# Will this change to a Trainium2 kernel pass its check?

The kernel runs 3 model parts in a row (bertl, olmo1, exaone) on the 8 cores of one Trainium2 chip. It is written with Tile and Bass and kept as a source tree under src/, which a build step joins into one file. The check builds it, runs it in the instruction-level simulator with the race detector on, and compares the outputs with a reference. The source before the change passes.

## The change

~~~diff
--- a/src/bertl/close.py
+++ b/src/bertl/close.py
@@ -1,21 +1,24 @@
 from src.bertl.config import EPS, VECTORS, group, pieces
 from src.common import rows, shares, vectors
-from src.common.order import after, end
-def run(k, name):
-    nc, t, g = k.nc, k.t, group(name)
-    ve, pe = k.ve[3], k.pe[3]
-    bank, sbank = (k.bank[i] for i in ((0, 1) if name == "A" else (3, 4)))
-    z, y0, tmp = (t[f"b_{n}{name}"] for n in ("z", "y0", "st"))
-    got = [t[f"b_g{p}"] for p in pieces(name)]
+from src.common.order import end
+BANKS = {"A": (0, 1), "B": (6, 4)}
+def add(k, name):
+    nc, t, g, pe = k.nc, k.t, group(name), k.pe[3]
+    bank, got = k.bank[BANKS[name][0]], [t[f"b_g{p}"] for p in pieces(name)]
     with k.section(f"b_close{name}") as ends:
         nc.tensor.matmul(bank[:, 0 : g.width], t["ident"][:], t[f"b_x1{name}"][:], start=True, stop=False, skip_group_check=True)
         vectors.add(k, bank, t[f"b_vec{name}"][:, VECTORS.index("b_down"), :], g.parts, g.width)
         pe.up(shares.add(k, bank, g.tok, range(g.parts), g.width, got, begun=True)[1])
-        after(nc.vector, pe)
+        end(ends, pe, bank, *got, t["ident"], t["sel16"], t[f"b_x1{name}"], t[f"b_vec{name}"], t[f"sel{g.parts}"])
+def norm(k, name):
+    t, g, ve = k.t, group(name), k.ve[3]
+    bank, sbank = (k.bank[i] for i in BANKS[name])
+    z, y0, tmp = (t[f"b_{n}{name}"] for n in ("z", "y0", "st"))
+    with k.section(f"b_norm_m{name}") as ends:
         rowz = bank[:, 0 : g.width]
         mean, rstd = rows.stats(k, rowz, g, tmp[:], sbank, EPS)
         rows.apply(k, y0[:], rowz, mean, rstd, t[f"b_g_m{name}"][:], t[f"b_b_m{name}"][:], z[:])
         end(ends, ve, z, y0, tmp, bank, sbank, t[f"b_g_m{name}"], t[f"b_b_m{name}"], t["eps5"])
-        end(ends, pe, *got, t["ident"], t["sel16"], t[g.mean], t[f"b_x1{name}"], t[f"b_vec{name}"], t[f"sel{g.parts}"])
+        end(ends, k.pe[3], t[g.mean])
         end(ends, k.po[2], t["half"])
 
--- a/src/bertl/ffn.py
+++ b/src/bertl/ffn.py
@@ -1,29 +1,31 @@
-from src.bertl.config import group, pieces
+from src.bertl.config import group
 from src.common import shares
 from src.common.base import ACT, P
 from src.common.order import end
-def up(k, name):
+def up(k, name, half):
     nc, t, g = k.nc, k.t, group(name)
     made, done = k.pe[0], k.ac[0]
-    hid, xg, n, blocks = t[f"b_hid{name}"], t[f"b_xg{name}"], 8 * g.tok, g.width // P
-    tiles = [(q * blocks + b, b * P + q * g.tok) for b in range(blocks) for q in range(g.parts)]
-    with k.section(f"b_up{name}") as ends:
+    hid, xg, blocks = t[f"b_hid{name}"], t[f"b_xg{name}{half}"], g.width // P
+    tiles = [(q * blocks + b, (b * g.parts + q) * 32) for b in range(blocks) for q in range(g.parts)]
+    with k.section(f"b_up{name}{half}") as ends:
         for j in range(4):
+            bank = k.bank[j][:, 0:256]
             for i, (kt, at) in enumerate(tiles):
-                ins = nc.tensor.matmul(k.bank[j][:, 0:n], t["b_wup"][:, kt, j::4], xg[:, :, at : at + g.tok], start=i == 0, stop=i == len(tiles) - 1)
+                ins = nc.tensor.matmul(bank, t["b_wup"][:, kt, j::4], xg[:, :, at : at + 32], start=i == 0, stop=i == len(tiles) - 1)
                 if not i and not j:
                     k.pe[1].up(ins)
             made.up(ins)
             nc.scalar.wait_ge(made.sem, j + 1)
-            done.up(nc.scalar.activation(shares.by_piece(hid[:, j, :], g.tok // 16), shares.by_core(k.bank[j][:, 0:n], g.tok // 16), ACT.Gelu_apprx_tanh, bias=t["b_bup"][:, j : j + 1], scale=1.0))
+            done.up(nc.scalar.activation(shares.by_piece(hid[:, j, 256 * half : 256 * half + 256], 2), shares.by_core(bank, 2), ACT.Gelu_apprx_tanh, bias=t["b_bup"][:, j : j + 1], scale=1.0))
         end(ends, done, hid, t["b_bup"], *k.bank[0:4])
         end(ends, made, xg, t["b_wup"])
 def down(k, name, lo, hi):
-    t, g, jobs = k.t, group(name), []
+    t, jobs = k.t, []
     hid = t[f"b_hid{name}"]
-    for h, p in list(enumerate(pieces(name)))[lo:hi]:
+    for n in range(lo, hi):
+        h, c = n // 2, n % 2 * 512
         xs = [hid[:, j, h * P : h * P + P] for j in range(4)]
-        jobs += [(t[f"b_s{p}"], slice(c, c + 512), xs, [t["b_wdn"][:, j, c : c + 512] for j in range(4)]) for c in (0, 512)]
+        jobs.append((t[f"b_s{name}{h}"], slice(c, c + 512), xs, [t["b_wdn"][:, j, c : c + 512] for j in range(4)]))
     banks = [k.bank[i] for i in ((4, 5, 6, 7) if name == "A" else (3, 4, 7))]
     shares.make(k, f"b_down{name}{lo}", jobs, (t["b_wdn"], hid), banks, by_act=name == "B")
 
--- a/src/bertl/out.py
+++ b/src/bertl/out.py
@@ -40,9 +40,10 @@
         end(ends, k.po[2], t["half"])
 def flip(k, name, g):
     t, ve = k.t, k.ve[3]
-    flips, out = [k.bank[i] for i in BANKS[name][2:]], t[f"b_x1t{name}"]
+    flips, outs = [k.bank[i] for i in BANKS[name][2:]], [t[f"b_x1t{name}{h}"] for h in range(g.tok // 32)]
     with k.section(f"b_flip{name}") as ends:
-        rows.flip(k, out, t[f"b_x1{name}"][:], flips, g.width)
-        end(ends, ve, out, *flips)
+        for out, at in zip(outs, rows.flip(k, outs, t[f"b_x1{name}"][:], flips, g.width)):
+            end(ends, ve, out, at=at)
+        end(ends, ve, *flips)
         end(ends, k.pe[3], t[f"b_x1{name}"], t["ident"])
 
--- a/src/bertl/plan.py
+++ b/src/bertl/plan.py
@@ -29,9 +29,8 @@
             (f"b_st{n}", 98 * KB + (0 if a else 64), (P, 12), F32, "b_out", "o_out"),
             (f"b_y0{n}", 204 * KB + (0 if a else 1024), (P, g.width), BF, "b_close", "o_out"),
         ]
-    for n, at, to in (("A", 94 * KB + 512, 51), ("B", 95 * KB + 512, 59)):
-        width = 512 if n == "A" else 256
-        rows += [(f"b_x1t{n}", at, (P, width), BF, "b_out", "b_up"), (f"b_xg{n}", to * KB, (P, 8, width), BF, "b_out", "b_down")]
+    for i, n in enumerate(("A0", "A1", "B0")):
+        rows += [(f"b_x1t{n}", 94 * KB + 512 * (i + 1), (P, 256), BF, "b_out", "b_up"), (f"b_xg{n}", (51 + 4 * i) * KB, (P, 8, 256), BF, "b_out", "b_down")]
     for i, n in enumerate((*pieces("A"), *pieces("B"))):
         rows += [(f"b_{x}{n}", (at + 2 * i) * KB, (P, 1024), BF, "b_attend", last) for x, at, last in (("s", 69, "o_enter"), ("g", 81, "o_out" if n in pieces("B") else "b_close"))]
     return rows
--- a/src/common/rows.py
+++ b/src/common/rows.py
@@ -38,7 +38,7 @@
         ve.up(nc.vector.tensor_scalar(out, scratch, rstd, None, ALU.mult))
     else:
         ve.up(nc.vector.scalar_tensor_tensor(out, scratch, rstd, bias, ALU.mult, ALU.add))
-def flip(k, out, src, banks, width, step=1):
+def flip(k, outs, src, banks, width, step=1):
     nc, t, ve, pe = k.nc, k.t, k.ve[3], k.pe[3]
     n = width // len(banks)
     after(nc.tensor, ve)
@@ -49,7 +49,14 @@
             block = src[:, b::step] if step > 1 else src[:, b * 128 : b * 128 + 128]
             ins = nc.tensor.transpose(to[:, j * 128 : j * 128 + 128], block, t["ident"][:])
         pe.up(ins)
-    for i, bank in enumerate(banks):
-        nc.vector.wait_ge(pe.sem, pe.n - len(banks) + 1 + i)
-        ve.up(nc.vector.tensor_copy(out[:, i * n : i * n + n], bank[:].bitcast(src.dtype)[:, 0:n]))
+    made = []
+    for j, out in enumerate(outs):
+        for i, bank in enumerate(banks):
+            if not j:
+                nc.vector.wait_ge(pe.sem, pe.n - len(banks) + 1 + i)
+            have = bank[:].bitcast(src.dtype)[:, 0:n].rearrange("p (x h i) -> p h x i", h=len(outs), i=32)[:, j]
+            m = n // len(outs)
+            ve.up(nc.vector.tensor_copy(out[:, i * m : i * m + m].rearrange("p (x i) -> p x i", i=32), have))
+        made.append(ve.n)
+    return made
 
--- a/src/olmo1/attend.py
+++ b/src/olmo1/attend.py
@@ -16,10 +16,10 @@
         k.nc.tensor.wait_ge(*soft.copied_at(u))
     for h in range(2):
         for j in range(i + 1):
-            ins = k.nc.tensor.matmul(po[:, h, i % 2 * P : i % 2 * P + P], k.t["o_v"][:, j, h * P : (h + 1) * P], k.t["o_pT"][:, i % 2, h, j * P : (j + 1) * P], start=j == 0, stop=j == i, skip_group_check=True)
+            ins = k.nc.tensor.matmul(po[:, h, i % 2 * P : i % 2 * P + P], k.t["o_v"][:, j, h * P : (h + 1) * P], k.t[f"o_pT{i // 2}"][:, i % 2, h, j * P : (j + 1) * P], start=j == 0, stop=j == i, skip_group_check=True)
     count.up(ins)
 def copy(k, soft, u, i):
-    soft.copy(u, k.t["o_pT"][:, i % 2, :, 0 : (i + 1) * P].rearrange("p h (j c) -> p h j c", c=P))
+    soft.copy(u, k.t[f"o_pT{i // 2}"][:, i % 2, :, 0 : (i + 1) * P].rearrange("p h (j c) -> p h j c", c=P))
 def scale(k, g, po, count):
     for h in range(2):
         count.up(k.nc.vector.tensor_tensor(by_piece(k.t[f"o_mixT{g}"][:, h, :], 2), by_core(po[:, h, :], 2), by_core(k.t["o_r"][:, h, :], 2), ALU.mult))
@@ -79,8 +79,8 @@
         soft.expo(1)
         nc.scalar.wait_ge(mixed.sem, 2)
         kept.up(nc.scalar.copy(t["o_r"][:], ro))
-        end(ends, made, t["o_ng"], *(t[f"o_raw{n}"] for n in "qkv"), t["swap"], bank[3])
-        end(ends, mixed, t["o_qk0"], t["o_qk1"], t["o_v"], t["o_p"], t["o_pT"], t["o_inv"], t["ident"], t["causal"])
+        end(ends, made, t["o_ng0"], t["o_ng1"], *(t[f"o_raw{n}"] for n in "qkv"), t["swap"], bank[3])
+        end(ends, mixed, t["o_qk0"], t["o_qk1"], t["o_v"], t["o_p"], t["o_pT0"], t["o_inv"], t["ident"], t["causal"])
         end(ends, soft.exped, *bank[0:2], t["o_sm"])
         end(ends, soft.copied, bank[4])
         end(ends, soft.recip, t["o_sm"])
@@ -94,7 +94,7 @@
         for v in range(2):
             ins = qkv.values(k, 1, v, k.bank[7])
         made.up(ins)
-        end(ends, made, t["o_ng"], *(t[f"o_raw{n}"] for n in "qkv"), k.bank[5], k.bank[7])
+        end(ends, made, t["o_ng1"], *(t[f"o_raw{n}"] for n in "qkv"), k.bank[5], k.bank[7])
 def second(k):
     nc, t, bank = k.nc, k.t, k.bank
     made, raw, turned = k.pe[3], k.ac[3], k.ve[4]
@@ -135,7 +135,7 @@
             soft.turn(0, wait=False)
             copy(k, soft, 0, self.i)
             end(ends, soft.flipped, t["o_p"], t["ident"])
-            end(ends, soft.copied, t["o_pT"], k.bank[self.to])
+            end(ends, soft.copied, t["o_pT1"], k.bank[self.to])
     def mix(self):
         k, t, nc = self.k, self.k.t, self.k.nc
         mixed, kept, scaled = k.pe[2], k.ac[1], k.ve[3]
@@ -151,7 +151,7 @@
                 end(ends, kept, k.bank[2])
                 end(ends, mixed, t["o_inv"], t["ident"])
             mix(k, None, 0, self.i, self.po, mixed)
-            end(ends, mixed, t["o_v"], t["o_pT"], k.bank[6])
+            end(ends, mixed, t["o_v"], t["o_pT1"], k.bank[6])
             if last:
                 nc.vector.wait_ge(kept.sem, 1)
                 nc.vector.wait_ge(mixed.sem, 2)
--- a/src/olmo1/enter.py
+++ b/src/olmo1/enter.py
@@ -15,8 +15,10 @@
 def flip(k):
     t, ve = k.t, k.ve[3]
     with k.section("o_enter_flip") as ends:
-        rows.flip(k, t["o_nt"], t["o_n0"][:], [k.bank[5], k.bank[6]], 512, step=4)
-        end(ends, ve, t["o_nt"], k.bank[5], k.bank[6])
+        outs = [t["o_nt0"], t["o_nt1"]]
+        for out, at in zip(outs, rows.flip(k, outs, t["o_n0"][:], [k.bank[5], k.bank[6]], 512, step=4)):
+            end(ends, ve, out, at=at)
+        end(ends, ve, k.bank[5], k.bank[6])
         end(ends, k.pe[3], t["ident"], t["o_n0"])
 def residual(k):
     nc, t = k.nc, k.t
--- a/src/olmo1/out.py
+++ b/src/olmo1/out.py
@@ -1,7 +1,7 @@
 from src.common import rows, shares, vectors
 from src.common.order import after, end
 from src.olmo1.config import EPS, G
-BANKS = {"A": (0, 1, 2, 5), "B": (6, 4, 7, 5)}
+BANKS = {"A": (0, 1, 2, 4), "B": (6, 4, 7, 5)}
 def project(k, name):
     t, jobs, mix = k.t, [], k.t[f"o_mixT{'AB'.index(name)}"]
     for h in range(2):
@@ -17,7 +17,7 @@
         made.up(shares.add(k, bank, G.tok, range(4), G.width, got, begun=True)[1])
         end(ends, made, bank, t["ident"], t["sel16"], t[f"o_yd{name}"], *got)
 def spread(k):
-    vectors.spread(k, "o_spread", [(k.t["o_gm"], k.t["o_vec"], k.t["o_vec"][:], G.parts)], (7,))
+    vectors.spread(k, "o_spread", [(k.t["o_gm"], k.t["o_vec"], k.t["o_vec"][:], G.parts)], (6,))
 def norm(k, name):
     nc, t = k.nc, k.t
     ve, kept = k.ve[3], k.ac[3]
@@ -36,7 +36,7 @@
     t, ve = k.t, k.ve[3]
     flips, out = [k.bank[i] for i in BANKS[name][2:]], t[f"o_ht{name}"]
     with k.section(f"o_flip{name}") as ends:
-        rows.flip(k, out, t[f"o_h2{name}"][:], flips, 512, step=4)
+        rows.flip(k, [out], t[f"o_h2{name}"][:], flips, 512, step=4)
         end(ends, ve, out, *flips)
         end(ends, k.pe[3], t[f"o_h2{name}"], t["ident"])
 
--- a/src/olmo1/plan.py
+++ b/src/olmo1/plan.py
@@ -6,12 +6,12 @@
     rows += [(f"o_cs{i}", (9 + i) * KB, (P, 4, P), BF, "start", "o_enter") for i in range(2)]
     rows += [("vec_a", 11 * KB, (P, 4, 4), BF, "start", "b_flip"), ("cols", 205 * KB + 512, (P, 16), F32, "b_flip", "b_down")]
     rows += [("o_cst", 194 * KB, (P, 2, 512), BF, "o_enter", "o_qkv")]
-    rows += [("o_n0", 96 * KB, (P, 512), BF, "b_close", "o_enter"), ("o_nt", 97 * KB, (P, 512), BF, "b_close", "o_enter")]
-    rows += [("o_ng", 175 * KB, (P, 8, 512), BF, "o_enter", "o_qkv")]
+    rows += [("o_n0", 96 * KB, (P, 512), BF, "b_close", "o_enter"), *((f"o_nt{i}", 97 * KB + 512 * i, (P, 256), BF, "b_close", "o_enter") for i in range(2))]
+    rows += [(f"o_ng{i}", (175 + 4 * i) * KB, (P, 8, 256), BF, "o_enter", "o_qkv") for i in range(2)]
     rows += [("o_rope", 77 * KB, (P, 4, 2, 256), BF, "o_qkv", "o_attend")]
     rows += [(f"o_qk{h}", (188 + 2 * h) * KB, (P, 2, 512), BF, "o_qkv", "o_attend") for h in range(2)]
     rows += [("o_v", 192 * KB, (P, 4, 256), BF, "o_qkv", "o_attend")]
-    rows += [("o_p", 184 * KB, (P, 2, 2, 512), BF, "o_attend", "o_attend"), ("o_pT", 163 * KB, (P, 2, 2, 512), BF, "o_attend", "o_attend")]
+    rows += [("o_p", 184 * KB, (P, 2, 2, 512), BF, "o_attend", "o_attend"), ("o_pT0", 163 * KB, (P, 2, 2, 512), BF, "o_attend", "o_attend"), ("o_pT1", 139 * KB, (P, 2, 2, 512), BF, "o_out", "o_out")]
     rows += [(f"o_mixT{i}", (198 + i) * KB, (P, 2, 256), BF, "o_attend", "o_out") for i in range(2)]
     rows += [("o_r", 201 * KB, (P, 2, 256), BF, "o_attend", "o_attend")]
     rows += [("o_sm", 205 * KB + 704, (P, 2, 4), F32, "o_attend", "o_attend"), ("o_inv", 205 * KB + 736, (P, 2, 2), BF, "o_attend", "o_attend")]
--- a/src/olmo1/qkv.py
+++ b/src/olmo1/qkv.py
@@ -1,16 +1,16 @@
 from src.common.base import ACT, ALU, P
 from src.olmo1.config import SCALE
-TILES = [(4 * q + b, b * 128 + q * 64) for b in range(4) for q in range(2)]
+TILES = [(4 * q + b, b * 64 + q * 32) for b in range(4) for q in range(2)]
 def project(k, g, h, bank):
     for i, n in enumerate("qk"):
         for j, (kt, at) in enumerate(TILES):
-            w, x = k.t[f"o_raw{n}"][:, kt, 128 * h : 128 * h + 128], k.t["o_ng"][:, :, at + 32 * g : at + 32 * g + 32]
+            w, x = k.t[f"o_raw{n}"][:, kt, 128 * h : 128 * h + 128], k.t[f"o_ng{g}"][:, :, at : at + 32]
             ins = k.nc.tensor.matmul(bank[:, 256 * i : 256 * i + 256], w, x, start=not i and not j, stop=j == 7, skip_group_check=True)
     return ins
 def values(k, g, v, bank):
     for j, (kt, at) in enumerate(TILES):
         for r in range(4):
-            x = k.t["o_ng"][:, 4 * v + r, at + 32 * g : at + 32 * g + 32]
+            x = k.t[f"o_ng{g}"][:, 4 * v + r, at : at + 32]
             to = bank[32 * r : 32 * r + 32, v * 256 : v * 256 + 256]
             ins = k.nc.tensor.matmul(to, x, k.t["o_rawv"][:, kt, :], start=not v and not j, stop=j == 7, skip_group_check=True)
     return ins
--- a/src/schedule.py
+++ b/src/schedule.py
@@ -35,7 +35,7 @@
     bridge(k, 7, 14)
     b_flip.run(k)
     out, got = ({n: [t[f"b_{x}{p}"] for p in pieces(n)] for n in "AB"} for x in "sg")
-    with meeting(k, [*got["A"], *got["B"], t["b_xgA"], t["b_xgB"]], sems=4) as m:
+    with meeting(k, [*got["A"], *got["B"], *(t[f"b_xg{c}"] for c in ("A0", "A1", "B0"))], sems=5) as m:
         b_attend.run(k)
         b_out.project(k, "A")
         scatter(m, 0, got["A"], out["A"])
@@ -44,93 +44,100 @@
         o_tables.columns(k)
         b_out.spread(k, ("g_a", "b_a"))
         b_out.residual(k)
-        e_loads.past(k, "k", 0, 2, gate=(k.pe[0], 1))
         bridge(k, 5, 8)
         b_out.add(k, "A")
         b_out.norm(k, "A", A)
         b_out.add(k, "B")
         b_out.flip(k, "A", A)
-        gather(m, 2, t["b_xgA"][:], t["b_x1tA"][:])
+        for i in range(2):
+            gather(m, 2 + i, t[f"b_xgA{i}"][:], t[f"b_x1tA{i}"][:])
         b_out.norm(k, "B", B)
         b_out.flip(k, "B", B)
-        gather(m, 3, t["b_xgB"][:], t["b_x1tB"][:])
+        gather(m, 4, t["b_xgB0"][:], t["b_x1tB0"][:])
     b_out.spread(k, ("g_m", "b_m"))
     o_fold.run(k, "q")
     bridge(k, 3, 6)
     o_loads.projections(k, "kv", gate=(k.pe[1], 1))
-    e_loads.past(k, "k", 2, 3)
-    with meeting(k, [*got["A"], *got["B"], t["o_ng"]], sems=4) as m:
-        b_ffn.up(k, "A")
-        for i in (0, 2):
-            b_ffn.down(k, "A", i, i + 2)
-            scatter(m, i // 2, got["A"][i : i + 2], out["A"][i : i + 2])
-        b_ffn.up(k, "B")
-        o_fold.run(k, "k")
+    e_loads.past(k, "k", 0, 3)
+    with meeting(k, [*got["A"], t["o_ng0"], t["o_ng1"]], sems=4) as m:
+        b_ffn.up(k, "A", 0)
+        b_ffn.up(k, "A", 1)
+        for i in range(2):
+            b_ffn.down(k, "A", 4 * i, 4 * i + 4)
+            scatter(m, i, got["A"][2 * i : 2 * i + 2], out["A"][2 * i : 2 * i + 2])
+        b_ffn.up(k, "B", 0)
         o_loads.output(k, gate=(k.pe[3], 1))
-        e_loads.past(k, "k", 3, 4)
-        b_close.run(k, "A")
+        o_loads.hidden(k, "g", (0,))
+        b_close.add(k, "A")
         b_ffn.down(k, "B", 0, 1)
+        b_close.norm(k, "A")
+        b_ffn.down(k, "B", 1, 3)
         o_enter.norm(k)
-        b_ffn.down(k, "B", 1, 2)
+        b_ffn.down(k, "B", 3, 4)
         o_enter.flip(k)
-        gather(m, 3, t["o_ng"][:], t["o_nt"][:])
-        scatter(m, 2, got["B"], out["B"])
+        for i in range(2):
+            gather(m, 2 + i, t[f"o_ng{i}"][:], t[f"o_nt{i}"][:])
+    o_fold.run(k, "k")
     o_fold.run(k, "v")
     o_tables.run(k)
     o_enter.residual(k)
-    bridge(k, 7, 24)
+    bridge(k, 7, 16)
 def olmo1(k):
     t = k.t
     o_loads.gain(k)
-    o_loads.hidden(k, "g", range(6), gate=(k.pe[3], 1))
+    o_loads.hidden(k, "g", range(1, 8), gate=(k.pe[3], 1))
     out, got = ({n: [t[f"o_{x}{n}{h}"] for h in range(2)] for n in "AB"} for x in "sg")
     late = {i: o_attend.Late(k, i) for i in (2, 3)}
-    with meeting(k, [*got["A"], *got["B"], t["o_hgA"]], sems=3) as m:
+    share, late_share = ([t[f"b_{x}{p}"] for p in pieces("B")] for x in "sg")
+    with meeting(k, [*got["A"], *got["B"], t["o_hgA"], *late_share], sems=4) as m:
+        scatter(m, 3, late_share, share)
         o_attend.first(k)
         o_out.project(k, "A")
         scatter(m, 0, got["A"], out["A"])
         o_attend.rest(k)
-        e_keys.run(k, 0, 2)
-        o_attend.second(k)
-        e_keys.run(k, 2, 4)
-        late[2].score()
         o_out.spread(k)
-        o_loads.hidden(k, "g", (6, 7), gate=(k.pe[1], 1))
+        e_keys.run(k, 0, 4)
+        e_loads.past(k, "k", 3, 4, gate=(k.pe[1], 1))
         o_out.add(k, "A")
         o_out.norm(k, "A")
         o_out.flip(k, "A")
         gather(m, 2, t["o_hgA"][:], t["o_htA"][:])
-        late[2].turn()
-        b_close.run(k, "B")
-        e_keys.run(k, 4, 6)
-        late[2].mix()
-        e_keys.run(k, 6, 8)
-        late[3].score()
+        b_close.add(k, "B")
+        b_close.norm(k, "B")
+        o_attend.second(k)
+        e_keys.run(k, 4, 8, by_act=True)
         o_loads.hidden(k, "u", range(8), gate=(k.pe[0], 1))
         o_loads.down(k, 2, 8)
         o_ffn.gates(k, 0, 1)
+        late[2].score()
+        o_ffn.gates(k, 1, 3)
+        late[2].turn()
+        late[3].score()
+        o_ffn.gates(k, 3, 4)
+        late[2].mix()
         late[3].turn()
-        o_ffn.gates(k, 1, 2)
+        o_ffn.gates(k, 4, 5)
         late[3].mix()
-        o_ffn.gates(k, 2, 3)
+        o_ffn.gates(k, 5, 6)
         o_out.project(k, "B")
         scatter(m, 1, got["B"], out["B"])
     y0 = {n: k.nc.dram_tensor(f"y0{n}", [8, 128, g.width], BF) for n, g in GROUPS}
-    o_ffn.gates(k, 3, 7)
+    o_ffn.gates(k, 6, 8)
     e_attend.clear(k)
+    o_ffn.ups(k, 0, 3)
     o_out.add(k, "B")
     o_loads.down(k, 0, 2)
     e_loads.queries(k)
     e_loads.past(k, "v", 0, 4)
     with meeting(k, [t["o_hgB"], *y0.values()]) as m:
-        o_ffn.gates(k, 7, 8)
+        o_ffn.ups(k, 3, 4)
         o_out.norm(k, "B")
-        o_ffn.ups(k, 0, 2)
+        o_ffn.ups(k, 4, 6)
         o_out.flip(k, "B")
         gather(m, 0, t["o_hgB"][:], t["o_htB"][:])
         for i, n in enumerate("AB"):
             gather(m, 1 + i, y0[n][:, :, :], t[f"b_y0{n}"][:])
-        o_ffn.ups(k, 2, 8)
+        o_ffn.ups(k, 6, 8)
     store_y0(k, y0)
 def shares_of(k, name):
     return ([[k.t[f"o_d{x}{name}{h}{i}"] for h in range(2)] for i in range(3)] for x in "sg")
@@ -182,30 +189,31 @@
     e_out.add_norm(k, "a", True)
     o_ffn.gate_up(k, "B", 13, 14)
     e_out.flip(k)
-    o_ffn.gate_up(k, "B", 14, 15)
+    o_ffn.gate_up(k, "B", 14, 16)
     e_ffn.run(k)
-    o_ffn.gate_up(k, "B", 15, 16)
     send, recv = shares_of(k, "B")
     with meeting(k, [*sum(recv, []), t["e_parts1"], t["o_allA"], *(t[f"o_allB{i}"] for i in range(3))], sems=8) as m:
+        o_ffn.down(k, "B", 0)
+        scatter(m, 0, recv[0], send[0])
+        send_rows(k, m, 4)
+        store_rows(k, "A")
+        o_ffn.down(k, "B", 1)
+        scatter(m, 1, recv[1], send[1])
         e_out.partial(k, "m", [f"e_wd{i}" for i in range(4)], "e_hid")
         gather_rows(m, 3, t["e_parts1"][:], t["e_part"][:])
-        send_rows(k, m, 4)
-        store_rows(k, "A")
-        o_ffn.down(k, "B", 0)
-        scatter(m, 0, recv[0], send[0])
-        e_out.total(k, "m", "e_parts1")
-        o_ffn.down(k, "B", 1)
-        scatter(m, 1, recv[1], send[1])
-        e_out.add_norm(k, "m", False)
         o_close.run(k, "B", (0,))
+        send_rows(k, m, 5, 0)
+        store_rows(k, "B", 0)
         o_ffn.down(k, "B", 2)
         scatter(m, 2, recv[2], send[2])
+        o_close.run(k, "B", (1,))
+        send_rows(k, m, 6, 1)
+        store_rows(k, "B", 1)
+        e_out.total(k, "m", "e_parts1")
+        e_out.add_norm(k, "m", False)
+        o_close.run(k, "B", (2,))
+        send_rows(k, m, 7, 2)
         for q in range(4):
             k.stores.put(k.outs[2][:, q * 512 : q * 512 + 512], t["e_xb"][32 * q : 32 * q + 16, :])
-        send_rows(k, m, 5, 0)
-        store_rows(k, "B", 0)
-        for i in (1, 2):
-            o_close.run(k, "B", (i,))
-            send_rows(k, m, 5 + i, i)
-            store_rows(k, "B", i)
+        store_rows(k, "B", 2)
 
~~~

## Review

The diff moves olmo1 attend work, renames o_pT into o_pT0 and o_pT1, and changes BANKS in src/olmo1/out.py. This read, reached from the attend.py hunks, asks which banks and tiles first uses.

~~~text
$ cat -n src/olmo1/attend.py | sed -n '1,80p'
1	from src.common.base import ACT, ALU, P
2	from src.common.order import after, end
3	from src.common.shares import by_core, by_piece
4	from src.common.softmax import Softmax
5	from src.olmo1 import qkv
6	def score(k, soft, u, i):
7	    nc, t = k.nc, k.t
8	    lo, m = i * P, (i + 1) * P
9	    for h in range(2):
10	        to, qk = soft.head(u, h), t[f"o_qk{h}"]
11	        nc.tensor.matmul(to, qk[:, 0, lo:m], qk[:, 1, 0:m], start=True, stop=False)
12	        ins = nc.tensor.matmul(to[:, lo:m], t["ident"][:], t["causal"][:], start=False, stop=True)
13	    soft.scored.up(ins)
14	def mix(k, soft, u, i, po, count):
15	    if soft:
16	        k.nc.tensor.wait_ge(*soft.copied_at(u))
17	    for h in range(2):
18	        for j in range(i + 1):
19	            ins = k.nc.tensor.matmul(po[:, h, i % 2 * P : i % 2 * P + P], k.t["o_v"][:, j, h * P : (h + 1) * P], k.t["o_pT"][:, i % 2, h, j * P : (j + 1) * P], start=j == 0, stop=j == i, skip_group_check=True)
20	    count.up(ins)
21	def copy(k, soft, u, i):
22	    soft.copy(u, k.t["o_pT"][:, i % 2, :, 0 : (i + 1) * P].rearrange("p h (j c) -> p h j c", c=P))
23	def scale(k, g, po, count):
24	    for h in range(2):
25	        count.up(k.nc.vector.tensor_tensor(by_piece(k.t[f"o_mixT{g}"][:, h, :], 2), by_core(po[:, h, :], 2), by_core(k.t["o_r"][:, h, :], 2), ALU.mult))
26	def first(k):
27	    nc, t, bank = k.nc, k.t, k.bank
28	    scores = [bank[u][:, 0 : 256 * (u + 1)].rearrange("p (h m) -> p h m", h=2) for u in range(2)]
29	    soft = Softmax(k, lambda u: (u + 1) * P, lambda u: scores[u : u + 1], [bank[4], bank[4]], t["o_p"], t["o_sm"], t["o_inv"])
30	    made, mixed = k.pe[3], k.pe[2]
31	    raw, kept = k.ac[3], k.ac[1]
32	    turned, scaled = k.ve[4], k.ve[3]
33	    po, ro = (bank[i][:].rearrange("p (h c) -> p h c", h=2) for i in (6, 2))
34	    with k.section("o_first") as ends:
35	        for h in range(2):
36	            made.up(qkv.project(k, 0, h, bank[h]))
37	        nc.tensor.wait_ge(raw.sem, 3)
38	        made.up(qkv.swap(k, bank[0], 0))
39	        qkv.values(k, 0, 0, bank[2])
40	        nc.tensor.wait_ge(raw.sem, 5)
41	        made.up(qkv.swap(k, bank[1], 1))
42	        made.up(qkv.values(k, 0, 1, bank[2]))
43	        made.up(qkv.project(k, 1, 0, bank[3]))
44	        nc.tensor.wait_ge(turned.sem, 6)
45	        score(k, soft, 0, 0)
46	        score(k, soft, 1, 1)
47	        soft.turn(0)
48	        mix(k, soft, 0, 0, po, mixed)
49	        nc.tensor.wait_ge(*soft.copied_at(0))
50	        soft.turn(1)
51	        nc.tensor.wait_ge(soft.recip.sem, 2)
52	        nc.tensor.wait_ge(raw.sem, 6)
53	        for h in range(2):
54	            for u in range(2):
55	                ins = soft.spread(ro[:, h, u * P : (u + 1) * P], u, h)
56	        mixed.up(ins)
57	        mix(k, soft, 1, 1, po, mixed)
58	        for h in range(2):
59	            nc.vector.wait_ge(raw.sem, 3 + 2 * h)
60	            if h:
61	                after(nc.vector, turned)
62	            qkv.turn(k, 0, h, bank[h], h, turned, (made.sem, 3 + h))
63	        soft.best(0)
64	        soft.best(1)
65	        for u in range(2):
66	            soft.inverse(u)
67	            copy(k, soft, u, u)
68	        nc.vector.wait_ge(kept.sem, 1)
69	        nc.vector.wait_ge(mixed.sem, 3)
70	        scale(k, 0, po, scaled)
71	        raw.up(nc.scalar.activation(t["junk"][:], t["half"][:], ACT.Exp))
72	        end(ends, raw, t["junk"], t["half"])
73	        for h in range(2):
74	            nc.scalar.wait_ge(made.sem, 1 + h)
75	            qkv.keep(k, bank[h], h, raw)
76	        nc.scalar.wait_ge(made.sem, 5)
77	        raw.up(nc.scalar.copy(t["o_v"][:, 0:2, :], bank[2][:].rearrange("p (t c) -> p t c", t=2)))
78	        soft.expo(0)
79	        soft.expo(1)
80	        nc.scalar.wait_ge(mixed.sem, 2)
~~~

The diff alone shows only parts of rest, second and Late. This read of the remainder of src/olmo1/attend.py asks which banks they hold and which counter each end names.

~~~text
$ cat -n src/olmo1/attend.py | sed -n '81,160p'
81	        kept.up(nc.scalar.copy(t["o_r"][:], ro))
82	        end(ends, made, t["o_ng"], *(t[f"o_raw{n}"] for n in "qkv"), t["swap"], bank[3])
83	        end(ends, mixed, t["o_qk0"], t["o_qk1"], t["o_v"], t["o_p"], t["o_pT"], t["o_inv"], t["ident"], t["causal"])
84	        end(ends, soft.exped, *bank[0:2], t["o_sm"])
85	        end(ends, soft.copied, bank[4])
86	        end(ends, soft.recip, t["o_sm"])
87	        end(ends, kept, bank[2])
88	        end(ends, turned, t["o_rope"], t["o_cst"])
89	        end(ends, scaled, t["o_mixT0"], t["o_r"], bank[6])
90	def rest(k):
91	    t, made = k.t, k.pe[3]
92	    with k.section("o_rest") as ends:
93	        made.up(qkv.project(k, 1, 1, k.bank[5]))
94	        for v in range(2):
95	            ins = qkv.values(k, 1, v, k.bank[7])
96	        made.up(ins)
97	        end(ends, made, t["o_ng"], *(t[f"o_raw{n}"] for n in "qkv"), k.bank[5], k.bank[7])
98	def second(k):
99	    nc, t, bank = k.nc, k.t, k.bank
100	    made, raw, turned = k.pe[3], k.ac[3], k.ve[4]
101	    with k.section("o_second") as ends:
102	        for h in range(2):
103	            qkv.keep(k, bank[3 + 2 * h], h, raw)
104	            after(nc.tensor, raw)
105	            made.up(qkv.swap(k, bank[3 + 2 * h], h))
106	        raw.up(nc.scalar.copy(t["o_v"][:, 2:4, :], bank[7][:].rearrange("p (t c) -> p t c", t=2)))
107	        for h in range(2):
108	            nc.vector.wait_ge(raw.sem, 2 + 2 * h)
109	            if h:
110	                after(nc.vector, turned)
111	            qkv.turn(k, 1, h, bank[3 + 2 * h], h, turned, (made.sem, 1 + h))
112	        end(ends, made, t["swap"])
113	        end(ends, raw, t["o_v"], bank[7])
114	        end(ends, turned, t["o_rope"], t["o_cst"], t["o_qk0"], t["o_qk1"], bank[3], bank[5])
115	class Late:
116	    def __init__(self, k, i):
117	        self.k, self.i = k, i
118	        self.a, self.b, self.to = ((3, 5, 4), (3, 5, 7))[i - 2]
119	        scores = [k.bank[j][:, 0 : (i + 1) * P].unsqueeze(1) for j in (self.a, self.b)]
120	        self.soft = Softmax(k, lambda u: (i + 1) * P, lambda u: scores, [k.bank[self.to]], k.t["o_p"], k.t["o_sm"], k.t["o_inv"][:, i - 2 : i - 1, :])
121	        self.po, self.ro = (k.bank[j][:].rearrange("p (h c) -> p h c", h=2) for j in (6, 2))
122	    def score(self):
123	        k, t, soft = self.k, self.k.t, self.soft
124	        with k.section(f"o_score{self.i}") as ends:
125	            score(k, soft, 0, self.i)
126	            soft.best(0)
127	            soft.expo(0)
128	            soft.inverse(0)
129	            end(ends, soft.scored, t["o_qk0"], t["o_qk1"], t["ident"], t["causal"])
130	            end(ends, soft.exped, k.bank[self.a], k.bank[self.b], t["o_p"], t["o_sm"])
131	            end(ends, soft.recip, t["o_sm"], t["o_inv"])
132	    def turn(self):
133	        k, t, soft = self.k, self.k.t, self.soft
134	        with k.section(f"o_turn{self.i}") as ends:
135	            soft.turn(0, wait=False)
136	            copy(k, soft, 0, self.i)
137	            end(ends, soft.flipped, t["o_p"], t["ident"])
138	            end(ends, soft.copied, t["o_pT"], k.bank[self.to])
139	    def mix(self):
140	        k, t, nc = self.k, self.k.t, self.k.nc
141	        mixed, kept, scaled = k.pe[2], k.ac[1], k.ve[3]
142	        last = self.i == 3
143	        with k.section(f"o_mix{self.i}") as ends:
144	            if last:
145	                for h in range(2):
146	                    for u in range(2):
147	                        ins = nc.tensor.matmul(self.ro[:, h, u * P : (u + 1) * P], t["o_inv"][:, u, h : h + 1].to_broadcast([P, P]), t["ident"][:], start=True, stop=True, skip_group_check=True)
148	                mixed.up(ins)
149	                nc.scalar.wait_ge(mixed.sem, 1)
150	                kept.up(nc.scalar.copy(t["o_r"][:], self.ro))
151	                end(ends, kept, k.bank[2])
152	                end(ends, mixed, t["o_inv"], t["ident"])
153	            mix(k, None, 0, self.i, self.po, mixed)
154	            end(ends, mixed, t["o_v"], t["o_pT"], k.bank[6])
155	            if last:
156	                nc.vector.wait_ge(kept.sem, 1)
157	                nc.vector.wait_ge(mixed.sem, 2)
158	                scale(k, 1, self.po, scaled)
159	                end(ends, scaled, t["o_mixT1"], t["o_r"], k.bank[6])
~~~

Banks 3, 5 and 7 are filled in first (line 43) and rest (lines 93 to 95) and read in second (lines 103 to 111), with e_keys.run, o_spread and b_close between them in the diff. This grep over src/enc asks which banks each file there names.

~~~text
$ grep -rnE 'bank\[|BANKS|banks =|by_act|, \([0-9, ]+\)\)$' src/enc
grep: src/enc: No such file or directory
~~~

The previous grep is bounded to one folder, src/enc, that does not exist. This grep over the whole of src asks where the e_keys module, the meeting, the phase limits and the Python helper functions named in the diff are defined.

~~~text
$ grep -rnE 'e_keys|def (meeting|end|after|section|gather|scatter|bridge|past|put|hidden|output|place|make)\b|PHASES|"o_out", "?' src
src/olmo1/plan.py:26:    rows += [("o_u", 196 * KB, (P, 512), F32, "o_out", "e_keys")]
src/olmo1/plan.py:32:            (f"o_x1{n}", (175 + 2 * i) * KB, (P, 512), F32, "o_out", "o_close" + n),
src/olmo1/plan.py:33:            (f"o_h2{n}", (179 + i) * KB, (P, 512), BF, "o_out", "o_ffnA"),
src/olmo1/plan.py:34:            (f"o_ht{n}", (181 + i) * KB, (P, 512), BF, "o_out", "o_ffnA"),
src/olmo1/plan.py:35:            (f"o_hg{n}", (184 if i else 167) * KB, (P, 8, 512), BF, "e_keys" if i else "o_out", "o_upB" if i else "o_ffnA"),
src/olmo1/plan.py:36:            (f"o_st{n}", 205 * KB + 832 + 64 * i, (P, 12), F32, "o_out", "o_out"),
src/olmo1/loads.py:12:def output(k, gate=None):
src/olmo1/loads.py:14:def hidden(k, n, which, gate=None):
src/bertl/loads.py:19:def hidden(k, gate):
src/schedule.py:9:from src.exaone import attend as e_attend, ffn as e_ffn, keys as e_keys, loads as e_loads, out as e_out
src/schedule.py:14:LIFE = ["start", "b_flip", "b_qkv", "b_attend", "b_out", "b_up", "b_down", "b_close", "o_enter", "o_qkv", "o_attend", "o_out", "e_keys"]
src/schedule.py:16:def place(k, arena):
src/schedule.py:93:        e_keys.run(k, 0, 2)
src/schedule.py:95:        e_keys.run(k, 2, 4)
src/schedule.py:105:        e_keys.run(k, 4, 6)
src/schedule.py:107:        e_keys.run(k, 6, 8)
src/common/first.py:4:    def put(self, out, src):
src/common/warm.py:9:def bridge(k, bank, n):
src/common/arena.py:10:    def place(self, table, life):
src/common/shares.py:6:def make(k, name, jobs, tensors, banks, by_act=False):
src/common/order.py:17:    def section(self, name):
src/common/order.py:28:def end(ends, count, *tensors, at=None):
src/common/order.py:30:def after(engine, count):
src/common/consts.py:21:def make(nc, t):
src/common/exchange.py:4:def meeting(k, recvs, stream=None, sems=None):
src/common/exchange.py:7:def scatter(cc, i, recvs, sends):
src/common/exchange.py:12:def gather(cc, i, recv, send):
src/exaone/plan.py:5:    rows += [(f"e_kp{i}", (19 + 4 * i) * KB, (P, 4, 8, 64), BF, "b_up", "e_keys") for i in range(4)]
src/exaone/plan.py:6:    rows += [(f"e_kT{i}", (3 + 4 * i) * KB, (P, 4, 512), BF, "e_keys", "e_attend") for i in range(4)]
src/exaone/loads.py:4:def past(k, n, lo, hi, gate=None):
src/exaone/loads.py:19:def output(k, gate):
src/exaone/keys.py:7:    with k.section(f"e_keys{lo}") as ends:
src/build.py:181:    def place(name):
~~~

The grep showed the LIFE order at line 14 of src/schedule.py and exaone keys at src/exaone/keys.py. This read asks which PSUM banks e_keys.run uses, since banks 3, 5 and 7 hold values between rest and second in the diff.

~~~text
$ cat -n src/exaone/keys.py | sed -n '1,40p'
1	from src.common.base import BF, P
2	from src.common.order import end
3	def run(k, lo, hi, by_act=False):
4	    nc, t = k.nc, k.t
5	    flipped, by_ve, by_ac, freed = k.pe[0], k.ve[0], k.ac[0], {}
6	    banks = [k.bank[i] for i in (1, 2, 4, 0)]
7	    with k.section(f"e_keys{lo}") as ends:
8	        for u in range(lo, hi):
9	            bank = banks[u % 4][:].bitcast(BF)
10	            if u >= lo + 4:
11	                nc.tensor.wait_ge(*freed[u - 4])
12	            for i in range(8):
13	                src = t[f"e_kp{u // 2}"][:, 2 * (u % 2) + i // 4, 2 * (i % 4) : 2 * (i % 4) + 2, :].rearrange("p c e -> p (c e)")
14	                ins = nc.tensor.transpose(bank[:, i * P : (i + 1) * P], src, t["ident"][:])
15	            made = flipped.up(ins)
16	            out = t[f"e_kT{u // 2}"][:, 2 * (u % 2) : 2 * (u % 2) + 2, :].rearrange("p b s -> p (b s)")
17	            engine, copy, by = (nc.scalar, nc.scalar.copy, by_ac) if by_act or u % 2 else (nc.vector, nc.vector.tensor_copy, by_ve)
18	            engine.wait_ge(flipped.sem, made)
19	            freed[u] = by.sem, by.up(copy(out, bank))
20	            end(ends, by, t[f"e_kT{u // 2}"], banks[u % 4])
21	            end(ends, flipped, t[f"e_kp{u // 2}"])
22	        end(ends, flipped, t["ident"])
~~~

The section and end helpers are at src/common/order.py lines 17 and 28 by the grep. This read asks how a tile's release is recorded, including with the at argument that the diff uses.

~~~text
$ cat -n src/common/order.py | sed -n '1,50p'
1	from contextlib import contextmanager
2	class Count:
3	    def __init__(self, tc, name):
4	        self.sem, self.n, self.past = tc.alloc_semaphore(name), 0, 0
5	    def up(self, ins, by=1):
6	        ins.then_inc(self.sem, by)
7	        self.n += by
8	        return self.n
9	class Kit:
10	    def __init__(self, tc, ins, outs):
11	        self.tc, self.nc, self.ins, self.outs = tc, tc.nc, ins, outs
12	        for name, n in (("pe", 4), ("ac", 4), ("ve", 5), ("po", 3)):
13	            setattr(self, name, [Count(tc, f"{name}{i}") for i in range(n)])
14	        self.counts = [*self.pe, *self.ac, *self.ve, *self.po]
15	        self.t = {}
16	    @contextmanager
17	    def section(self, name):
18	        for c in self.counts:
19	            c.past, c.n = c.past + c.n, 0
20	        ends, done = [], {}
21	        with self.tc.tile_critical(name=name, done=done):
22	            yield ends
23	            for c in self.counts:
24	                if c.n:
25	                    done[c.sem, c.n] = []
26	            for c, n, tensors in ends:
27	                done.setdefault((c.sem, n), []).extend(x[:] for x in tensors)
28	def end(ends, count, *tensors, at=None):
29	    ends.append((count, count.n if at is None else at, tensors))
30	def after(engine, count):
31	    engine.wait_ge(count.sem, count.n)
~~~

The grep showed o_hgA at 167 KB and o_hgB at 184 KB in src/olmo1/plan.py. This read asks which tiles occupy 139 to 143 KB, where the diff puts o_pT1, and the other changed addresses.

~~~text
$ cat -n src/olmo1/plan.py | sed -n '1,60p'
1	from src.common.arena import KB
2	from src.common.base import BF, F32, P
3	def table():
4	    rows = [(f"o_raw{n}", at * KB, (P, 16, 256), BF, first, "o_qkv") for n, at, first in (("q", 155, "start"), ("k", 139, "b_up"), ("v", 147, "b_up"))]
5	    rows += [("o_fold", 163 * KB, (P, 4, 256), F32, "b_out", "b_down")]
6	    rows += [(f"o_cs{i}", (9 + i) * KB, (P, 4, P), BF, "start", "o_enter") for i in range(2)]
7	    rows += [("vec_a", 11 * KB, (P, 4, 4), BF, "start", "b_flip"), ("cols", 205 * KB + 512, (P, 16), F32, "b_flip", "b_down")]
8	    rows += [("o_cst", 194 * KB, (P, 2, 512), BF, "o_enter", "o_qkv")]
9	    rows += [("o_n0", 96 * KB, (P, 512), BF, "b_close", "o_enter"), ("o_nt", 97 * KB, (P, 512), BF, "b_close", "o_enter")]
10	    rows += [("o_ng", 175 * KB, (P, 8, 512), BF, "o_enter", "o_qkv")]
11	    rows += [("o_rope", 77 * KB, (P, 4, 2, 256), BF, "o_qkv", "o_attend")]
12	    rows += [(f"o_qk{h}", (188 + 2 * h) * KB, (P, 2, 512), BF, "o_qkv", "o_attend") for h in range(2)]
13	    rows += [("o_v", 192 * KB, (P, 4, 256), BF, "o_qkv", "o_attend")]
14	    rows += [("o_p", 184 * KB, (P, 2, 2, 512), BF, "o_attend", "o_attend"), ("o_pT", 163 * KB, (P, 2, 2, 512), BF, "o_attend", "o_attend")]
15	    rows += [(f"o_mixT{i}", (198 + i) * KB, (P, 2, 256), BF, "o_attend", "o_out") for i in range(2)]
16	    rows += [("o_r", 201 * KB, (P, 2, 256), BF, "o_attend", "o_attend")]
17	    rows += [("o_sm", 205 * KB + 704, (P, 2, 4), F32, "o_attend", "o_attend"), ("o_inv", 205 * KB + 736, (P, 2, 2), BF, "o_attend", "o_attend")]
18	    rows += [("o_st0", 205 * KB + 768, (P, 12), F32, "b_close", "o_enter")]
19	    rows += [("o_wo", 131 * KB, (P, 2, 2048), BF, "b_out", "o_out")]
20	    for n, x, at in (("A", "s", (123, 127)), ("A", "g", (107, 111)), ("B", "s", (147, 151)), ("B", "g", (99, 103))):
21	        rows += [(f"o_{x}{n}{h}", at[h] * KB, (P, 2048), BF, "o_attend", "o_out") for h in range(2)]
22	    rows += [(f"o_wg{i}", (35 + 4 * i) * KB, (P, 2, 1024), BF, "o_qkv", "o_upB") for i in range(8)]
23	    rows += [(f"o_wu{i}", (67 + 4 * i) * KB, (P, 2, 1024), BF, "o_ffnA", "o_upB") for i in range(8)]
24	    rows += [(f"o_wd{j}", (99 + 4 * j) * KB, (P, 2048), BF, "o_ffnA", "o_downB") for j in range(8)]
25	    rows += [("o_gm", 183 * KB, (P, 512), BF, "o_attend", "o_out"), ("o_vec", 200 * KB, (4, 512), BF, "o_qkv", "o_out"), ("o_hid", 131 * KB, (P, 8, 256), BF, "o_ffnA", "o_downB")]
26	    rows += [("o_u", 196 * KB, (P, 512), F32, "o_out", "e_keys")]
27	    rows += [("o_sgA", 163 * KB, (P, 8, 256), BF, "o_ffnA", "o_ffnA")]
28	    rows += [("o_sg", 163 * KB, (P, 2, 256), BF, "o_closeA", "o_upB")]
29	    for i, n in enumerate("AB"):
30	        rows += [
31	            (f"o_yd{n}", (202 + i) * KB, (P, 512), BF, "o_enter", "o_out"),
32	            (f"o_x1{n}", (175 + 2 * i) * KB, (P, 512), F32, "o_out", "o_close" + n),
33	            (f"o_h2{n}", (179 + i) * KB, (P, 512), BF, "o_out", "o_ffnA"),
34	            (f"o_ht{n}", (181 + i) * KB, (P, 512), BF, "o_out", "o_ffnA"),
35	            (f"o_hg{n}", (184 if i else 167) * KB, (P, 8, 512), BF, "e_keys" if i else "o_out", "o_upB" if i else "o_ffnA"),
36	            (f"o_st{n}", 205 * KB + 832 + 64 * i, (P, 12), F32, "o_out", "o_out"),
37	        ]
38	    rows += [("o_y1A", 164 * KB, (P, 512), BF, "o_closeA", "end"), ("o_allA", 51 * KB, (P, 8, 512), BF, "o_downB", "end")]
39	    for i in range(3):
40	        rows += [(f"o_allB{i}", (59 + 8 * i) * KB, (P, 8, 512), BF, "o_downB", "end"), (f"o_y1B{i}", (83 + i) * KB, (P, 512), BF, "o_downB", "end")]
41	        for n, first, last in (("A", "o_ffnA", "o_closeA"), ("B", "o_downB", "o_closeB")):
42	            rows += [(f"o_d{x}{n}{h}{i}", (base + 4 * h + (0, 2, 3)[i]) * KB, (P, 512 if i else 1024), BF, first, last) for x, base in (("s", 135), ("g", 143)) for h in range(2)]
43	    return rows
~~~

src/exaone/keys.py lines 6 to 20 use banks 0, 1, 2 and 4, so banks 3, 5 and 7 survive there; o_pT1 at 139 KB begins after o_rawk. o_rope at 77 KB and o_wg0 at 35 KB begin at o_qkv. How does src/schedule.py place lives, and what does it run before the moved calls?

~~~text
$ cat -n src/schedule.py | sed -n '10,80p'
10	from src.exaone import plan as e_plan, qkv as e_qkv
11	from src.olmo1 import attend as o_attend, close as o_close, enter as o_enter, ffn as o_ffn, fold as o_fold, loads as o_loads, out as o_out
12	from src.olmo1 import plan as o_plan, qkv as o_qkv, tables as o_tables
13	from src.olmo1.config import PARTS
14	LIFE = ["start", "b_flip", "b_qkv", "b_attend", "b_out", "b_up", "b_down", "b_close", "o_enter", "o_qkv", "o_attend", "o_out", "e_keys"]
15	LIFE += ["o_ffnA", "o_closeA", "e_qkv", "e_attend", "e_flip", "e_mix", "e_out", "e_norm", "e_ffn", "e_close", "o_upB", "o_downB", "o_closeB", "end"]
16	def place(k, arena):
17	    for table in (consts.table("start", "end"), b_plan.table(), o_plan.table(), e_plan.table()):
18	        arena.place(table, LIFE)
19	def run(k):
20	    bertl(k)
21	    olmo1(k)
22	    group_b(k)
23	def bertl(k):
24	    t = k.t
25	    b_loads.first(k)
26	    k.stores = Stores(k)
27	    consts.make(k.nc, t)
28	    b_loads.vectors(k)
29	    o_loads.first(k)
30	    e_loads.first(k)
31	    e_qkv.tables(k)
32	    b_loads.hidden(k, gate=(k.pe[2], 3))
33	    b_loads.own(k)
34	    o_loads.projections(k, "q")
35	    bridge(k, 7, 14)
36	    b_flip.run(k)
37	    out, got = ({n: [t[f"b_{x}{p}"] for p in pieces(n)] for n in "AB"} for x in "sg")
38	    with meeting(k, [*got["A"], *got["B"], t["b_xgA"], t["b_xgB"]], sems=4) as m:
39	        b_attend.run(k)
40	        b_out.project(k, "A")
41	        scatter(m, 0, got["A"], out["A"])
42	        b_out.project(k, "B")
43	        scatter(m, 1, got["B"], out["B"])
44	        o_tables.columns(k)
45	        b_out.spread(k, ("g_a", "b_a"))
46	        b_out.residual(k)
47	        e_loads.past(k, "k", 0, 2, gate=(k.pe[0], 1))
48	        bridge(k, 5, 8)
49	        b_out.add(k, "A")
50	        b_out.norm(k, "A", A)
51	        b_out.add(k, "B")
52	        b_out.flip(k, "A", A)
53	        gather(m, 2, t["b_xgA"][:], t["b_x1tA"][:])
54	        b_out.norm(k, "B", B)
55	        b_out.flip(k, "B", B)
56	        gather(m, 3, t["b_xgB"][:], t["b_x1tB"][:])
57	    b_out.spread(k, ("g_m", "b_m"))
58	    o_fold.run(k, "q")
59	    bridge(k, 3, 6)
60	    o_loads.projections(k, "kv", gate=(k.pe[1], 1))
61	    e_loads.past(k, "k", 2, 3)
62	    with meeting(k, [*got["A"], *got["B"], t["o_ng"]], sems=4) as m:
63	        b_ffn.up(k, "A")
64	        for i in (0, 2):
65	            b_ffn.down(k, "A", i, i + 2)
66	            scatter(m, i // 2, got["A"][i : i + 2], out["A"][i : i + 2])
67	        b_ffn.up(k, "B")
68	        o_fold.run(k, "k")
69	        o_loads.output(k, gate=(k.pe[3], 1))
70	        e_loads.past(k, "k", 3, 4)
71	        b_close.run(k, "A")
72	        b_ffn.down(k, "B", 0, 1)
73	        o_enter.norm(k)
74	        b_ffn.down(k, "B", 1, 2)
75	        o_enter.flip(k)
76	        gather(m, 3, t["o_ng"][:], t["o_nt"][:])
77	        scatter(m, 2, got["B"], out["B"])
78	    o_fold.run(k, "v")
79	    o_tables.run(k)
80	    o_enter.residual(k)
~~~

The scatter of the B shares moves past o_tables and bridge, and the load of o_wg0 moves forward. This grep asks who writes o_rope and which banks gates takes.

~~~text
$ grep -rnE 'o_rope|gate=|gate:|gate\)|bank\[|banks\)|for u in|\* KB, .*(b_up|b_wup|b_wdn|b_down|b_close)|def (run|gates|ups|spread|columns|past|hidden|bridge)' src
src/olmo1/tables.py:3:def columns(k):
src/olmo1/tables.py:8:def run(k):
src/olmo1/tables.py:13:        bank = k.bank[1][:].bitcast(BF)
src/olmo1/tables.py:16:                ins = nc.tensor.transpose(bank[:, (4 * i + b) * P : (4 * i + b + 1) * P], t[f"o_cs{i}"][:, b, :], t["ident"][:])
src/olmo1/tables.py:19:        nc.vector.tensor_copy(cst[:, 0, :], bank[:, 0:512])
src/olmo1/tables.py:20:        nc.vector.tensor_scalar(cst[0:64, 1, :], bank[0:64, 512:1024], -1.0, None, ALU.mult)
src/olmo1/tables.py:21:        ve.up(nc.vector.tensor_copy(cst[64:128, 1, :], bank[64:128, 512:1024]))
src/olmo1/tables.py:23:        end(ends, ve, cst, k.bank[1])
src/olmo1/close.py:9:def run(k, name, parts):
src/olmo1/close.py:12:    bank, rows = k.bank[7 if name == "A" else 4], rows_of(parts)
src/olmo1/close.py:19:        ve.up(nc.vector.tensor_tensor(target(k, name, parts[0])[rows, :], bank[rows, :], t[f"o_x1{name}"][rows, :], ALU.add))
src/olmo1/plan.py:4:    rows = [(f"o_raw{n}", at * KB, (P, 16, 256), BF, first, "o_qkv") for n, at, first in (("q", 155, "start"), ("k", 139, "b_up"), ("v", 147, "b_up"))]
src/olmo1/plan.py:5:    rows += [("o_fold", 163 * KB, (P, 4, 256), F32, "b_out", "b_down")]
src/olmo1/plan.py:7:    rows += [("vec_a", 11 * KB, (P, 4, 4), BF, "start", "b_flip"), ("cols", 205 * KB + 512, (P, 16), F32, "b_flip", "b_down")]
src/olmo1/plan.py:9:    rows += [("o_n0", 96 * KB, (P, 512), BF, "b_close", "o_enter"), ("o_nt", 97 * KB, (P, 512), BF, "b_close", "o_enter")]
src/olmo1/plan.py:11:    rows += [("o_rope", 77 * KB, (P, 4, 2, 256), BF, "o_qkv", "o_attend")]
src/olmo1/fold.py:3:def run(k, n):
src/olmo1/fold.py:8:        for u in range(8):
src/olmo1/enter.py:9:        mean, rstd = rows.stats(k, y[:], ENTRY, t["o_st0"][:], k.bank[2], EPS)
src/olmo1/enter.py:12:        end(ends, ve, y, n0, t["o_st0"], k.bank[2], t["eps6"])
src/olmo1/enter.py:18:        rows.flip(k, t["o_nt"], t["o_n0"][:], [k.bank[5], k.bank[6]], 512, step=4)
src/olmo1/enter.py:19:        end(ends, ve, t["o_nt"], k.bank[5], k.bank[6])
src/olmo1/ffn.py:10:        ins = k.nc.tensor.matmul(bank[:, 0:256], w, k.t[f"o_hg{name}"][:, :, at : at + 32], start=i == 0, stop=i == 15)
src/olmo1/ffn.py:12:def gates(k, lo, hi):
src/olmo1/ffn.py:19:            made.up(project(k, "A", "g", j, k.bank[j % 4]))
src/olmo1/ffn.py:21:            acted.up(nc.scalar.activation(t["o_sgA"][:, j, :], k.bank[j % 4][:, 0:256], ACT.Silu))
src/olmo1/ffn.py:23:        end(ends, acted, t["o_sgA"], *(k.bank[j % 4] for j in range(lo, min(hi, lo + 4))))
src/olmo1/ffn.py:24:def ups(k, lo, hi):
src/olmo1/ffn.py:31:            made.up(project(k, "A", "u", j, k.bank[j % 4]))
src/olmo1/ffn.py:33:            done.up(nc.vector.tensor_tensor(by_piece(t["o_hid"][:, j, :], 2), by_core(k.bank[j % 4][:, 0:256], 2), by_core(t["o_sgA"][:, j, :], 2), ALU.mult))
src/olmo1/ffn.py:35:        end(ends, done, t["o_sgA"], t["o_hid"], *(k.bank[j % 4] for j in range(lo, min(hi, lo + 4))))
src/olmo1/ffn.py:43:        for u in range(lo, hi):
src/olmo1/ffn.py:45:            bank, free = k.bank[u % 4], (acted, done)[u % 2]
src/olmo1/ffn.py:54:                acted.up(nc.scalar.activation(sg[:, j % 2, :], bank[:, 0:256], ACT.Silu))
src/olmo1/ffn.py:59:                done.up(nc.vector.tensor_tensor(by_piece(hid[:, j, :], 2), by_core(bank[:, 0:256], 2), by_core(sg[:, j % 2, :], 2), ALU.mult))
src/olmo1/ffn.py:64:            end(ends, acted if n == "g" else done, sg, *(k.bank[b] for m, b in used if m == n))
src/olmo1/ffn.py:74:    shares.make(k, f"o_down{name}{part}", jobs, (t["o_hid"], *(t[f"o_wd{j}"] for j in range(8))), k.bank[0:4])
src/olmo1/loads.py:10:def projections(k, names, gate=None):
src/olmo1/loads.py:11:    k.stream.feed("o_raw", [(k.t[f"o_raw{n}"], [(k.t[f"o_raw{n}"][:].rearrange("p (q b) c -> p q (b c)", q=4), by_four(k.ins[f"olmo1_w_{n}"]))]) for n in names], gate=gate)
src/olmo1/loads.py:12:def output(k, gate=None):
(254 lines in all)
~~~

src/olmo1/ffn.py lines 19 to 33 use banks j modulo 4, and the new BANKS entry of A and keys avoid 3, 5 and 7; the cut list did not show o_rope or gates fully. The load of e_kp3 gets gate k.pe[1] before e_keys 4 to 8. Where is pe[1] raised?

~~~text
$ grep -rnE 'pe\[[01]\]|pe\.sem|gate\b.*(wait|=None|if )|def feed|t\["o_rope"\]|\((35|39|43|47|51|59|61|63|77|139|141) \*? ?KB|, (35|43|51|55|59|63|77|79|139) \* KB|\((3|5|6|13)[0-9] \+|\(19 \+' src
src/olmo1/tables.py:10:    pe, ve = k.pe[0], k.ve[0]
src/olmo1/tables.py:18:        nc.vector.wait_ge(pe.sem, 1)
src/olmo1/plan.py:11:    rows += [("o_rope", 77 * KB, (P, 4, 2, 256), BF, "o_qkv", "o_attend")]
src/olmo1/plan.py:22:    rows += [(f"o_wg{i}", (35 + 4 * i) * KB, (P, 2, 1024), BF, "o_qkv", "o_upB") for i in range(8)]
src/olmo1/plan.py:23:    rows += [(f"o_wu{i}", (67 + 4 * i) * KB, (P, 2, 1024), BF, "o_ffnA", "o_upB") for i in range(8)]
src/olmo1/plan.py:38:    rows += [("o_y1A", 164 * KB, (P, 512), BF, "o_closeA", "end"), ("o_allA", 51 * KB, (P, 8, 512), BF, "o_downB", "end")]
src/olmo1/plan.py:40:        rows += [(f"o_allB{i}", (59 + 8 * i) * KB, (P, 8, 512), BF, "o_downB", "end"), (f"o_y1B{i}", (83 + i) * KB, (P, 512), BF, "o_downB", "end")]
src/olmo1/ffn.py:14:    made, acted = k.pe[0], k.ac[0]
src/olmo1/ffn.py:26:    made, done = k.pe[0], k.ve[0]
src/olmo1/ffn.py:38:    made = {"g": k.pe[0], "u": k.pe[1]}
src/olmo1/loads.py:10:def projections(k, names, gate=None):
src/olmo1/loads.py:12:def output(k, gate=None):
src/olmo1/loads.py:14:def hidden(k, n, which, gate=None):
src/olmo1/loads.py:15:    src = k.ins["olmo1_w_gate" if n == "g" else "olmo1_w_up"]
src/olmo1/loads.py:20:def down(k, lo, hi, gate=None):
src/olmo1/attend.py:88:        end(ends, turned, t["o_rope"], t["o_cst"])
src/olmo1/attend.py:114:        end(ends, turned, t["o_rope"], t["o_cst"], t["o_qk0"], t["o_qk1"], bank[3], bank[5])
src/olmo1/qkv.py:19:        count.up(k.nc.scalar.activation(k.t["o_rope"][:, ring, i, :], bank[:, 256 * i : 256 * i + 256], ACT.Copy, scale=scale))
src/olmo1/qkv.py:21:    return k.nc.tensor.matmul(bank[:], k.t["swap"][:], k.t["o_rope"][:, ring, :, :].rearrange("p n c -> p (n c)"), start=True, stop=True)
src/olmo1/qkv.py:25:    a, b = t["o_rope"][:, 2, :, :], t["o_rope"][:, 3, :, :]
src/olmo1/qkv.py:26:    count.up(nc.vector.tensor_tensor(a, t["o_rope"][:, ring, :, :], cos, ALU.mult))
src/olmo1/out.py:13:    nc, t, made = k.nc, k.t, k.pe[1]
src/bertl/flip.py:11:    flipped, by_ve, by_ac = k.pe[0], k.ve[0], k.ac[0]
src/bertl/plan.py:22:    rows += [("b_wup", 35 * KB, (P, 8, 512), BF, "start", "b_down"), ("b_wdn", 43 * KB, (P, 4, 1024), BF, "start", "o_enter")]
src/bertl/ffn.py:7:    made, done = k.pe[0], k.ac[0]
src/bertl/ffn.py:15:                    k.pe[1].up(ins)
src/bertl/out.py:6:    nc, t, made = k.nc, k.t, k.pe[0]
src/bertl/out.py:22:    t, g, made = k.t, group(name), k.pe[0]
src/schedule.py:47:        e_loads.past(k, "k", 0, 2, gate=(k.pe[0], 1))
src/schedule.py:60:    o_loads.projections(k, "kv", gate=(k.pe[1], 1))
src/schedule.py:98:        o_loads.hidden(k, "g", (6, 7), gate=(k.pe[1], 1))
src/schedule.py:109:        o_loads.hidden(k, "u", range(8), gate=(k.pe[0], 1))
src/common/stream.py:8:    n = min(max(1, size // SLICE), dst.shape[1])
src/common/stream.py:9:    w = dst.shape[1] // n
src/common/stream.py:17:    def feed(self, name, loads, queue=None, gate=None):
src/common/rows.py:53:        nc.vector.wait_ge(pe.sem, pe.n - len(banks) + 1 + i)
src/common/vectors.py:9:            bank, width = k.bank[banks[i % len(banks)]], dst.shape[1]
src/common/exchange.py:13:    to = "S p R f" if recv.shape[1] == 8 else "S R p f"
src/common/softmax.py:25:            n = x.shape[1]
src/common/softmax.py:64:        lhs = self.inv[:, u, h : h + 1].to_broadcast([P, out.shape[0]])
(54 lines in all)
~~~

src/olmo1/out.py line 17 raises pe[1] in add, so the e_kp3 gate opens before e_keys 4 to 8; the cut list did not show how a gate is applied. e_out.partial now follows the first two o_ffn.down calls of B. Until which life do e_wd, e_hid, e_part and e_parts1 last, and who lies at 139 KB?

~~~text
$ cat -n src/exaone/plan.py | sed -n '1,50p'
1	from src.common.arena import KB
2	from src.common.base import BF, F32, P
3	def table():
4	    rows = [("e_g", 2048, (P, 64), BF, "start", "b_flip"), ("e_cs", 2176, (P, 2, 32), BF, "start", "b_flip"), ("e_tab", 206 * KB + 512, (P, 2, 64), F32, "start", "e_qkv")]
5	    rows += [(f"e_kp{i}", (19 + 4 * i) * KB, (P, 4, 8, 64), BF, "b_up", "e_keys") for i in range(4)]
6	    rows += [(f"e_kT{i}", (3 + 4 * i) * KB, (P, 4, 512), BF, "e_keys", "e_attend") for i in range(4)]
7	    rows += [(f"e_vp{i}", (19 + 4 * i) * KB, (P, 4, 8, 64), BF, "o_ffnA", "e_mix") for i in range(4)]
8	    rows += [(f"e_w{n}", at * KB, (P, 16, m), BF, "o_ffnA", "e_qkv") for n, at, m in (("q", 151, 256), ("k", 159, 64), ("v", 161, 64))]
9	    rows += [(f"e_wo{i}", (192 + 4 * i) * KB, (P, 2048), BF, "o_ffnA", "e_out") for i in range(2)]
10	    rows += [("e_wg", 135 * KB, (P, 16, 512), BF, "e_qkv", "e_ffn"), *((f"e_wu{i}", (151 + 4 * i if i < 3 else 19) * KB, (P, 4, 512), BF, "e_attend" if i < 3 else "e_out", "e_ffn") for i in range(4))]
11	    rows += [(f"e_wd{i}", (3 + 4 * i) * KB, (P, 2048), BF, "e_flip", "e_close") for i in range(4)]
12	    rows += [("e_xr", 167 * KB, (P, 4, 512), BF, "o_closeA", "e_qkv"), ("e_parts0", 171 * KB, (P, 4, 512), BF, "o_closeA", "e_norm"), ("e_parts1", 167 * KB, (P, 4, 512), BF, "e_ffn", "e_close")]
13	    rows += [("e_x1", 175 * KB, (P, 512), F32, "e_qkv", "e_close"), ("e_y", 179 * KB, (P, 512), F32, "e_out", "e_close"), ("e_part", 181 * KB, (P, 512), BF, "e_out", "e_close")]
14	    rows += [(f"e_g{n}", (182 + i) * KB, (P, 512), BF, "o_closeA", "e_close") for i, n in enumerate("am")]
15	    rows += [("e_qb", 200 * KB, (P, 16, 32), BF, "o_ffnA", "e_attend"), ("e_xT", 201 * KB, (P, 17, 16), BF, "o_ffnA", "e_qkv")]
16	    rows += [("e_mT", 201 * KB + 544, (P, 2, 32), BF, "o_ffnA", "e_out"), ("e_hid", 201 * KB + 672, (P, 4, 32), BF, "o_ffnA", "e_close")]
17	    rows += [("e_kn", 201 * KB + 928, (P, 16), BF, "e_attend", "e_attend"), ("e_rs", 201 * KB + 960, (P, 2), F32, "e_qkv", "e_qkv")]
18	    rows += [("e_u", 202 * KB, (P, 2, 64), F32, "e_qkv", "e_qkv"), ("e_v", 202 * KB + 512, (P, 2, 64), F32, "e_qkv", "e_qkv"), ("e_qd", 203 * KB, (P, 2, 2, 64), BF, "e_qkv", "e_attend")]
19	    rows += [("e_vn", 203 * KB + 512, (16, 64), BF, "e_qkv", "e_mix"), ("e_sm", 203 * KB + 640, (P, 8), F32, "e_attend", "e_mix"), ("e_pnm", 203 * KB + 672, (P, 16), BF, "e_attend", "e_flip")]
20	    rows += [("e_pn", 203 * KB + 704, (16, P), BF, "e_flip", "e_mix"), *((f"e_p{i}", (204 - 39 * i) * KB, (P, 4, P), BF, "e_attend", "e_flip") for i in range(2))]
21	    rows += [("e_pT", 179 * KB, (P, 2, 4, P), BF, "e_flip", "e_mix"), ("e_m", 181 * KB, (P, 256), BF, "e_mix", "e_mix")]
22	    rows += [("e_xb", 165 * KB, (P, 512), BF, "e_out", "e_close"), ("e_x1h", 166 * KB, (P, 256), BF, "e_norm", "e_ffn")]
23	    rows += [("e_sg", 166 * KB + 512, (P, 4, 16), BF, "e_ffn", "e_ffn"), ("e_ss", 166 * KB + 640, (P, 2), F32, "e_out", "e_close")]
24	    return rows
~~~

The diff lets o_out BANKS A take 0, 1, 2 and 4 and o_spread take 6, while banks 3, 5 and 7 wait for second. This read asks which banks project, add, spread, norm and flip use in src/olmo1/out.py.

~~~text
$ cat -n src/olmo1/out.py | sed -n '1,42p'
1	from src.common import rows, shares, vectors
2	from src.common.order import after, end
3	from src.olmo1.config import EPS, G
4	BANKS = {"A": (0, 1, 2, 5), "B": (6, 4, 7, 5)}
5	def project(k, name):
6	    t, jobs, mix = k.t, [], k.t[f"o_mixT{'AB'.index(name)}"]
7	    for h in range(2):
8	        xs = [mix[:, i, h * 128 : h * 128 + 128] for i in range(2)]
9	        jobs += [(t[f"o_s{name}{h}"], slice(c, c + 512), xs, [t["o_wo"][:, i, c : c + 512] for i in range(2)]) for c in range(0, 2048, 512)]
10	    banks = [k.bank[i] for i in ((0, 1, 2, 4) if name == "A" else (3, 4, 5, 7))]
11	    shares.make(k, f"o_project{name}", jobs, (mix, t["o_wo"]), banks)
12	def add(k, name):
13	    nc, t, made = k.nc, k.t, k.pe[1]
14	    bank, got = k.bank[BANKS[name][0]], [t[f"o_g{name}{h}"] for h in range(2)]
15	    with k.section(f"o_add{name}") as ends:
16	        nc.tensor.matmul(bank[:], t["ident"][:], t[f"o_yd{name}"][:], start=True, stop=False, skip_group_check=True)
17	        made.up(shares.add(k, bank, G.tok, range(4), G.width, got, begun=True)[1])
18	        end(ends, made, bank, t["ident"], t["sel16"], t[f"o_yd{name}"], *got)
19	def spread(k):
20	    vectors.spread(k, "o_spread", [(k.t["o_gm"], k.t["o_vec"], k.t["o_vec"][:], G.parts)], (7,))
21	def norm(k, name):
22	    nc, t = k.nc, k.t
23	    ve, kept = k.ve[3], k.ac[3]
24	    bank, sbank = (k.bank[i] for i in BANKS[name][:2])
25	    x1, h2, tmp = (t[f"o_{n}{name}"] for n in ("x1", "h2", "st"))
26	    with k.section(f"o_norm{name}") as ends:
27	        mean, rstd = rows.stats(k, bank[:], G, tmp[:], sbank, EPS)
28	        rows.apply(k, h2[:], bank[:], mean, rstd, t["o_gm"][:], None, t["o_u"][:])
29	        after(nc.scalar, ve)
30	        kept.up(nc.scalar.copy(x1[:], bank[:]))
31	        end(ends, ve, h2, tmp, sbank, t["o_u"], t["o_gm"], t["eps6"])
32	        end(ends, kept, x1, bank)
33	        end(ends, k.pe[3], t["mean4"])
34	        end(ends, k.po[2], t["half"])
35	def flip(k, name):
36	    t, ve = k.t, k.ve[3]
37	    flips, out = [k.bank[i] for i in BANKS[name][2:]], t[f"o_ht{name}"]
38	    with k.section(f"o_flip{name}") as ends:
39	        rows.flip(k, out, t[f"o_h2{name}"][:], flips, 512, step=4)
40	        end(ends, ve, out, *flips)
41	        end(ends, k.pe[3], t[f"o_h2{name}"], t["ident"])
~~~

src/exaone/plan.py lines 11 to 16 keep e_wd, e_hid, e_part and e_parts1 clear of the B buffers in olmo1/plan.py lines 39 to 42, and out.py takes the banks described. Open: stream.py, arena.py, exchange.py and the bodies of exaone/out.py. Does the changed kernel pass the check?

## Verdict

1. The change splits the xgA and ng gathers by halves, splits b_close, moves the B share exchange into olmo1, and runs second after the A norm and e_keys 0 to 4.
2. Banks 3, 5 and 7, filled by first (line 43) and rest (lines 93 to 95), are unread until second. This hazard weighs most. Previously o_out A flipped through 5 and o_spread used 7, both after second. Now they use 4 and 6; keys.py line 6 uses 0, 1, 2, 4; b_close B uses 6, 4. Closed.
3. Bank 6 holds late[2].mix until late[3].mix. Gates use j modulo 4 (ffn.py line 19) and scores use 3, 5. Closed.
4. o_pT1 at 139 to 143 KB follows o_rawk, which rest ends; o_sgA at 163 KB meets o_pT0, whose use ends in first. Closed against both plans read.
5. o_rope at 77 KB is written in first, after the share scatter is issued; tables.py writes o_cst. The wait is likely tile tracking.
6. The e_kp3 gate on pe[1] opens in o_out.add (line 17), ahead of e_keys 4 to 8. Likely no cycle; stream.py is unread.
7. Flip order x, h, 32 matches at = (b * parts + q) * 32 and TILES. Closed.
8. e_close tiles avoid the o_downB tiles of the plans. The e_out bodies and exchange.py stay open, weighed as unlikely to fail.

Forecast: passes.

## The check

~~~text
tile_stack_bertl_olmo1_exaone.py: 41 modules, 1795 lines
Relative error of output 0 in the simulator: 3.572e-03
Relative error of output 1 in the simulator: 6.363e-03
Relative error of output 2 in the simulator: 9.200e-03
1 passed
~~~

## What the pass rests on

The changed kernel passed, which answers the question about the check; the unread bodies stay unexplained. The buffer choice with most weight is the spread bank: rest fills bank 7 with values and second reads them later. Does moving only o_spread back to bank 7 destroy them?

Bank 6 in spread (src/olmo1/out.py line 20) protects bank 7, which rest fills with the value projections of group 1 and second copies to o_v[:, 2:4, :] at line 106 of src/olmo1/attend.py. The change runs o_spread between those two. With bank 7 the gain vector should overwrite the values. The end entries still order rest, spread and second, and the bank is one tensor, so no race or uninitialized message should appear. The late attention blocks should mix gains instead of values, giving wrong values in output 1.

~~~diff
--- a/src/olmo1/out.py
+++ b/src/olmo1/out.py
@@ -17,7 +17,7 @@
         made.up(shares.add(k, bank, G.tok, range(4), G.width, got, begun=True)[1])
         end(ends, made, bank, t["ident"], t["sel16"], t[f"o_yd{name}"], *got)
 def spread(k):
-    vectors.spread(k, "o_spread", [(k.t["o_gm"], k.t["o_vec"], k.t["o_vec"][:], G.parts)], (6,))
+    vectors.spread(k, "o_spread", [(k.t["o_gm"], k.t["o_vec"], k.t["o_vec"][:], G.parts)], (7,))
 def norm(k, name):
     nc, t = k.nc, k.t
     ve, kept = k.ve[3], k.ac[3]
~~~

wrong values: the build and the run should finish without a race report, and the comparison should fail on output 1, with a relative error far above 6.363e-03; output 0 likely stays at 3.572e-03.

~~~text
tile_stack_bertl_olmo1_exaone.py: 41 modules, 1795 lines
Relative error of output 0 in the simulator: 3.572e-03
Relative error of output 1 in the simulator: 4.438e-01
Relative error of output 2 in the simulator: 9.200e-03
E   AssertionError: relative error 4.437585e-01 > 2e-2 in output 1
E   assert 0.443758519593865 < 0.02
1 failed
~~~

## Why

In the changed src/schedule.py, o_spread and the A add, norm and flip run between o_attend.rest and o_attend.second. In that span bank 7 holds the value projections of group 1, and banks 3 and 5 hold its other projections, until second reads them. In src/olmo1/out.py the change moves o_spread from bank 7 to 6 and the last flip bank of A from 5 to 4. With o_spread alone back on bank 7, output 1 failed at 4.438e-01 without a race report, while outputs 0 and 2 kept their errors. That bears out the choice for bank 7; the runs do not isolate bank 5 or the rest of the change. In these runs the kernel held where o_spread wrote no bank that second had still to read, and failed where it did.

Read before the verdict: src/olmo1/attend.py:1-80, src/olmo1/attend.py:81-160, src/exaone/keys.py:1-40, src/common/order.py:1-50, src/olmo1/plan.py:1-60, src/schedule.py:10-80, src/exaone/plan.py:1-50, src/olmo1/out.py:1-42.
